# Will this change to a Trainium2 kernel pass its check?

The kernel runs 3 model parts in a row (internvit, dcn, santa) on the 8 cores of one Trainium2 chip. It is written with Tile and Bass and kept as a source tree under src/, which a build step joins into one file. The check builds it, runs it in the instruction-level simulator with the race detector on, and compares the outputs with a reference. The source before the change passes.

## The change

~~~diff
--- a/src/common/flow.py
+++ b/src/common/flow.py
@@ -18,8 +18,8 @@
         self.done, self.lanes, self.section, self.loads = done, lanes, section, {}
         for name, lane in lanes.items():
             setattr(self, name, lane)
-    def load(self, lane, sem, out, in_):
-        lane.eng.dma_start(out=out, in_=in_).then_inc(sem, 16)
+    def load(self, lane, sem, out, in_, **how):
+        lane.eng.dma_start(out=out, in_=in_, **how).then_inc(sem, 16)
         self.loads[sem] = self.loads.get(sem, 0) + 16
         return (sem, self.loads[sem], self.section)
     def finish(self, mark, *tensors):
--- a/src/common/stream.py
+++ b/src/common/stream.py
@@ -16,19 +16,23 @@
             if i == part:
                 return self.slot(key)[:, at : at + a * b].rearrange("p (a b) -> p a b", a=a)
             at += a * b
-    def issue(self, flow, upto, credit=None):
+    def issue(self, flow, upto, credit=None, fine=False):
         flow.sp.wait(credit)
         last = self.keys.index(upto)
         while self.next <= last:
             key = self.keys[self.next]
-            for part, (src, _) in enumerate(self.loads[key]):
-                self.marks[key] = flow.load(flow.sp, self.sems[self.slots[key]], self.view(key, part), src)
+            for part, (src, (a, b)) in enumerate(self.loads[key]):
+                out, sem = self.view(key, part), self.sems[self.slots[key]]
+                if not fine:
+                    self.marks[key] = flow.load(flow.sp, sem, out, src)
+                for i in range(a if fine else 0):
+                    self.marks[key] = flow.load(flow.sp, sem, out[:, i, :], src[:, i, :], max_dma_last_dim=512)
             flow.finish(self.marks[key], self.slot(key))
             self.next += 1
-    def behind_sends(self, flow, upto):
+    def behind_sends(self, flow, upto, **how):
         m = flow.pool.tick(flow.pool.eng.memset(self.beat[:], 0.0))
         flow.finish(m, self.beat)
-        self.issue(flow, upto, m)
+        self.issue(flow, upto, m, **how)
     def ready(self, lane, key):
         lane.wait(self.marks[key])
 
--- a/src/internvit/attend.py
+++ b/src/internvit/attend.py
@@ -22,8 +22,6 @@
         f.dve.wait(m)
         self.free[u] = f.dve.tick(nc.vector.tensor_reduce(v.mneg[:, s % 2, qb, 64:65], buf[:], AX.XY, ALU.max, negate=True))
         self.units += 1
-    def projected(self, f):
-        return (f.pe.sem, f.pe.n, f.pe.section)
     def max_row(self, f, s):
         half, h = STAGES[s]
         v, nc = self.v, self.k.nc
--- a/src/internvit/enter.py
+++ b/src/internvit/enter.py
@@ -6,19 +6,18 @@
 def run(k, v, att):
     pp = k.arena.pp
     with k.flows.section("vit_attention") as f:
-        k.stream.issue(f, "c0")
-        k.spid = k.nc.sync.partition_id()
+        k.stream.issue(f, "down3")
         turn, proj = Turn(k, f, v), Project(k, f, v)
         vbank = [pp[2][:, i, :].rearrange("p (b c) -> p b c", b=4) for i in range(2)]
+        rows_of_bias(k, f, v)
         turn.block(2)
         turn.block(3)
-        rows_of_bias(k, f, v)
         proj.lift()
         xa = [turn.out[i] for i in range(2, 4)]
         k0, q, k1 = pp[1][:, 0, :], pp[1][:, 1, :], pp[3][:, 0, :]
-        proj.heads(1, 0, k0, xa)
         turn.block(4)
         turn.block(5)
+        proj.heads(1, 0, k0, xa)
         proj.heads(0, 0, q, xa)
         turn.block(6)
         turn.block(7)
@@ -33,21 +32,21 @@
         f.pe.wait(proj.spreadable)
         proj.values(0, vbank[0], xa, 0)
         att.max_unit(f, 0, 0, [proj.done[1, 0, 0], proj.done[0, 0, 0], proj.done[1, 1, 0], proj.columns])
+        att.max_unit(f, 0, 1, [turned, proj.copied[1, 1]])
         proj.values(0, vbank[0], xa, 1)
-        att.max_unit(f, 0, 1, [turned, proj.copied[1, 1]])
+        att.max_unit(f, 0, 2)
         proj.values(1, vbank[1], xb, 0)
-        att.max_unit(f, 0, 2)
+        att.max_unit(f, 0, 3)
         proj.values(1, vbank[1], xb, 1)
-        att.max_unit(f, 0, 3)
-        f.pe.wait(proj.done[0, 0, 0], proj.copied[0, 0])
-        proj.heads(0, 1, q, xb)
-        proj.close(0, 1, q)
         att.max_row(f, 0)
         f.pe.wait(proj.done["v", 1], proj.done["v", 0])
-        projected = att.projected(f)
-        att.mixfree = [proj.copied[1, 0], proj.copied[0, 1]]
-        att.ready = {1: [proj.done[1, 0, 1], proj.done[0, 0, 1], proj.done[1, 1, 1]], 2: [proj.done[0, 1, 0]], 3: [proj.done[0, 1, 1]]}
-        att.stage(f, 0, True)
+        att.mixfree = [proj.copied[1, 0], None]
+        att.ready[1] = [proj.done[1, 0, 1], proj.done[0, 0, 1], proj.done[1, 1, 1]]
+        f.pe.wait(proj.done[0, 0, 0], proj.copied[0, 0])
+        half = lambda i: lambda: proj.heads(0, 1, q, xb, range(4 * i, 4 * i + 4))
+        att.stage(f, 0, True, between={5: [half(0)], 6: [half(1), lambda: proj.close(0, 1, q)]})
+        att.mixfree[1] = proj.copied[0, 1]
+        att.ready.update({2: [proj.done[0, 1, 0]], 3: [proj.done[0, 1, 1]]})
         att.stage(f, 1, True, v.mixa)
         att.stage(f, 2, True, v.mixa)
         last = att.read[att.blocks - 1]
@@ -55,8 +54,8 @@
         f.finish(att.exps[att.blocks - 1], pp[2])
         f.finish(att.row[3], v.qa, pp[0], pp[3])
         f.finish(last, pp[1], v.qa, v.ka, v.va, v.pT, k.c.ident)
-        f.finish(projected, v.xnT)
-        f.finish(att.read[0], v.srall, v.lift, k.c.invs, k.c.inv)
+        f.finish(proj.closed[0, 1], v.xnT)
+        f.finish(att.read[8], v.srall, v.lift, k.c.invs, k.c.inv)
         f.finish(proj.done[0, 1, 1], v.rsb, v.raw)
         f.finish(proj.done["v", 1], v.rscol)
         f.finish(proj.const, v.head, v.tail, k.c.rest, k.c.turn)
--- a/src/internvit/half_b.py
+++ b/src/internvit/half_b.py
@@ -16,7 +16,7 @@
 def run(k, v, m, att):
     pp = k.arena.pp
     with k.flows.section("vit_half_b") as f:
-        k.stream.behind_sends(f, "su0")
+        k.stream.behind_sends(f, "c1")
         xt, xb = prepare(k, f, v, m, pp[3][:, 1, :].bitcast(BF16).rearrange("p (k q) -> p k q", k=8))
         a = Half(k, f, v, m, "A", pp[0][:, 1, 0:128], f.dve)
         banks = [pair[:, 0, 0:256].rearrange("p (k q) -> p k q", k=4) for pair in (pp[0], pp[3])]
--- a/src/internvit/ln1.py
+++ b/src/internvit/ln1.py
@@ -14,28 +14,30 @@
     k.nc.scalar.preload_act_table_set(LOG_EXP)
     k.apid = k.nc.scalar.partition_id()
     xl = f.load(f.act, k.sems.own[0], v.xl[:], x[bass.ds(k.apid * P, P), :])
+    issued = f.act.tick(k.nc.scalar.copy(v.mr[:, 2:3], k.c.turn[:]))
+    f.finish(issued, k.c.turn)
     for i, n in enumerate(("g_a", "b_a")):
         f.load(f.act, k.sems.early, v.gb[:, i, :], ins[cfg.N + n].rearrange("(p j) -> p j", p=P))
     for b, n in enumerate("qkv"):
         e = f.load(f.act, k.sems.early, v.brow[0:1, b, :], ins[cfg.N + "b_" + n].rearrange("(o c) -> o c", o=1))
-    issued = f.act.tick(k.nc.scalar.copy(v.mr[:, 2:3], k.c.turn[:]))
-    f.finish(issued, k.c.turn)
     quarter(0)
+    f.sp.wait(issued)
     weights = [f.load(f.sp, k.sems.w[b], v.wraw[:, b], ins[cfg.N + "w_" + n].rearrange("(p j) c -> p j c", p=P)) for b, n in enumerate("qkv")]
     for mark in weights:
         f.finish(mark, v.wraw)
-    f.sp.wait(issued)
     for i in range(1, 4):
         quarter(i)
     f.finish(k.late.load(f, f.sp, k.sems.late), v.pk1)
     return xl, e, weights, issued
 def own_rows(k, v):
-    pairs = k.ins[cfg.N + "x"][0:384, :].rearrange("(n t) c -> t n c", t=2)
     x = k.ins[cfg.N + "x"]
+    pairs = x[0:384, :].rearrange("(n t) c -> t n c", t=2)
+    with k.flows.section("vit_first_loads") as f:
+        k.stream.issue(f, "up0")
     with k.flows.section("vit_own") as f:
-        pid = k.nc.gpsimd.partition_id()
+        k.spid = k.nc.sync.partition_id()
         for at, n, rows in ((0, 24, pairs[1]), (24, 24, pairs[0]), (48, 16, x[384:512, :]), (64, 64, x[512:1024, :])):
-            own = f.load(f.pool, k.sems.own[1], v.xo[at : at + n, :], rows[bass.ds(pid * n, n), :])
+            own = f.load(f.sp, k.sems.own[1], v.xo[at : at + n, :], rows[bass.ds(k.spid * n, n), :])
         f.finish(own, v.xo)
 def padding(k, v):
     with k.flows.section("vit_padding") as f:
@@ -46,12 +48,13 @@
         xl, e, weights, issued = start_loads(k, f, v)
         zeroed = f.dve.tick(nc.vector.memset(v.bsel[:], 0.0))
         f.finish(f.dve.tick(nc.vector.memset(v.lift[:], 0.0)), v.lift)
+        fixed_parts(k, f, v)
         warm(k, pp[1][:, 0, :], 16)
         turn = Turn(k, f, v)
         f.pe.wait(v.loaded[0])
         turn.block(0)
         turn.block(1)
-        warm(k, pp[1][:, 0, :], 24)
+        warm(k, pp[1][:, 0, :], 40)
         f.dve.wait(statistics_of(k, f, v.st6, v.xl, 2, xl))
         m = aggregate(k, f, [v.mr[:, 0:2]], [v.st6[:]])
         f.act.wait(m)
@@ -77,16 +80,15 @@
         f.finish(m, v.sr, v.mr, v.t9, v.lnv, v.xl, v.st6, c.eps6, pp[2])
         f.finish(t, c.ident, c.ones, pp[1])
         scale_weights(f, bsel, *weights)
-        fixed_parts(k, f, v)
         for b, pair in ((0, pp[0]), (1, pp[3])):
             f.finish(turn.out[b], v.xnT, pair)
 def fixed_parts(k, f, v):
-    for part, value, tensors in ((v.va[:, 0, :, 64:128], 1.0, ()), (v.va[:, 1, :, 0:64], 1.0, (v.va,)), (v.mneg[:], 0.0, (v.mneg,))):
+    parts = ((v.va[:, 0, :, 64:128], 1.0, ()), (v.va[:, 1, :, 0:64], 1.0, (v.va,)), (v.mneg[:], 0.0, (v.mneg,)))
+    parts += ((v.ka[64:128, :, :], 1.0, (v.ka,)), (v.qa[64:128, :, :], 0.0, (v.qa,)))
+    for part, value, tensors in parts:
         m = f.pool.tick(k.nc.gpsimd.memset(part, value))
         f.pool.wait(m)
         f.finish(m, *tensors)
-    for t, value in ((v.ka, 1.0), (v.qa, 0.0)):
-        f.finish(f.dve.tick(k.nc.vector.memset(t[64:128, :, :], value)), t)
 class Turn:
     def __init__(self, k, f, v):
         self.k, self.f, self.v = k, f, v
--- a/src/internvit/mlp.py
+++ b/src/internvit/mlp.py
@@ -7,7 +7,7 @@
     nc, pp = k.nc, k.arena.pp
     k.pid = nc.vector.partition_id()
     with k.flows.section("vit_mlp_a") as f:
-        k.stream.behind_sends(f, "sd0")
+        k.stream.behind_sends(f, "su2")
         nc.scalar.preload_act_table_set(GELU)
         b = Half(k, f, v, m, "B", pp[3][:, 1, 0:128], f.dve)
         up = Up(k, f, m, "A")
--- a/src/internvit/qkv.py
+++ b/src/internvit/qkv.py
@@ -23,7 +23,7 @@
         f.finish(m, v.ws, v.wraw, v.gain)
 class Project:
     def __init__(self, k, f, v):
-        self.k, self.f, self.v, self.done, self.copied = k, f, v, {}, {}
+        self.k, self.f, self.v, self.done, self.copied, self.closed = k, f, v, {}, {}, {}
         rows = v.srall[:].rearrange("p r c -> p (r c)")
         self.halves = [rows[:, cfg.HALF * h : cfg.HALF * (h + 1)].rearrange("p (n t) -> p t n", t=2) for h in range(2)]
     def rows(self, half, b):
@@ -59,7 +59,7 @@
         f, v, nc = self.f, self.v, self.k.nc
         s = slice(half * cfg.HALF, (half + 1) * cfg.HALF)
         f.pe.wait(self.const)
-        m = f.pe.tick(nc.tensor.matmul(bank, v.lift[:, P * i : P * (i + 1)], self.halves[half], start=False, stop=True))
+        m = self.closed[i, half] = f.pe.tick(nc.tensor.matmul(bank, v.lift[:, P * i : P * (i + 1)], self.halves[half], start=False, stop=True))
         out, a = (v.qa, v.ka)[i], slice(64, P)
         f.dve.wait(m, self.spreadable)
         self.done[i, half, 0] = f.dve.tick(nc.vector.tensor_mul(out[0:64, 0, s], bank[0:64, :], v.rsb[0:64, half, :]))
--- a/src/santa/mlp.py
+++ b/src/santa/mlp.py
@@ -7,7 +7,7 @@
 def run_up(k, s, b, c):
     pp, nc = k.arena.pp, k.nc
     with k.flows.section("santa_up") as f:
-        k.stream.behind_sends(f, "sd3")
+        k.stream.behind_sends(f, "sd3", fine=True)
         for p in (b, c):
             p.within(f)
         norm = Norm(k, f, s, spread(k, f, s, pp[2], b.evacuate), pp[2])
--- a/src/schedule.py
+++ b/src/schedule.py
@@ -24,8 +24,8 @@
 def internvit(k, line, v, m, d, s, att):
     ln1.statistics(k, v, lambda f, *ready: qkv.scale_weights(k, f, v, *ready))
     line.gather((v.srall[0 : ln1.ROWS], v.sr[0 : ln1.ROWS], "R p c -> S p R c"))
+    ln1.own_rows(k, v)
     enter.run(k, v, att)
-    ln1.own_rows(k, v)
     enter.to_owners(line, v.mixa, v.gotA)
     line.settle()
     half_b.run(k, v, m, att)
@@ -35,6 +35,8 @@
     vmlp.first(k, v, m, lambda f: weights.fold(k, f), lambda f: small_loads(k, f, d, s))
     line.to_sibling(m.hB[:, 1], m.hB[:, 0])
     line.settle()
+    with k.flows.section("vit_load") as f:
+        k.stream.behind_sends(f, "su3", fine=True)
     line.to_sibling(m.gA[:], m.sA[:])
     vmlp.second_up(k, m)
     vmlp.total_a(k, m)
~~~

## Review

The change issues the stream loads up to up0 before enter and gives later issues other end keys, moves own_rows onto the SP queue before enter, and reorders projection work. Which files make up src/, so that the arena and semaphore definitions can be opened?

~~~text
$ wc -l src/*
    1 src/NAME
  206 src/build.py
   35 src/common/arena.py
   37 src/common/consts.py
   70 src/common/exchange.py
   50 src/common/flow.py
   17 src/common/kernel.py
   30 src/common/norm.py
   31 src/common/params.py
   18 src/common/pe.py
   33 src/common/stream.py
    9 src/common/types.py
    7 src/dcn/config.py
   76 src/dcn/cross0.py
   90 src/dcn/cross1.py
   61 src/dcn/finish.py
   12 src/dcn/parts.py
   45 src/dcn/plan.py
   16 src/dcn/rows.py
   22 src/dcn/weights.py
  103 src/internvit/attend.py
   17 src/internvit/config.py
   64 src/internvit/enter.py
   31 src/internvit/feed.py
   41 src/internvit/half_b.py
  109 src/internvit/ln1.py
   94 src/internvit/mlp.py
   53 src/internvit/norm2.py
   68 src/internvit/plan.py
   85 src/internvit/qkv.py
   23 src/main.py
   28 src/outputs.py
    8 src/santa/config.py
   33 src/santa/down.py
   50 src/santa/mlp.py
   29 src/santa/plan.py
   52 src/santa/up.py
   99 src/schedule.py
   34 src/setup.py
 1887 total
~~~

The listing gave src/setup.py at 34 lines. What slots and semaphores does the kernel set up, and in which order are the stream keys listed?

~~~text
$ cat -n src/setup.py | sed -n '1,34p'
1	from types import SimpleNamespace
2	from src.common.params import Pack
3	from src.dcn import config as dcn
4	from src.dcn import plan as dplan
5	from src.dcn.parts import PARTS, Part
6	from src.internvit import config as vit
7	from src.internvit import plan as vplan
8	from src.santa import config as santa
9	from src.santa import plan as splan
10	SLOTS = [*range(19), 0, 12, 9]
11	def setup(k):
12	    sem, ins = k.tc.alloc_semaphore, k.ins
13	    some = lambda name, n: [sem(f"{name}{i}") for i in range(n)]
14	    k.sems = SimpleNamespace(x=some("x", 4), own=some("own", 2), w=some("w", 3), early=sem("early"), late=sem("late"), tail=sem("tail"), rows=sem("rows"))
15	    k.stream.plan(vit.loads(ins) + dcn.loads(ins) + santa.loads(ins), SLOTS)
16	    place, over = k.arena.place, k.arena.over_slots
17	    v, m, d, s = place("vit", vplan.ENTER), place("mlp", vplan.MLP), place("dcn", dplan.PLACES), place("santa", splan.PLACES)
18	    more = [(d, place("dcn2", dplan.LATER)), (d, over("dcn3", dplan.OVER_UP, 2, 4)), (d, over("dcn4", dplan.OVER_C0, 10)), (d, over("dcn5", dplan.OVER_H2, 2, 4)), (d, over("dcn6", dplan.OVER_WO, 1))]
19	    more += [(s, place("santa2", splan.OVER_Y)), (s, over("santa3", splan.OVER_UP, 2, 4))]
20	    more += [(s, over(f"santa_{n}", places, n)) for n, places in splan.OVER_SLOTS.items()]
21	    for layer, tensors in more:
22	        vars(layer).update(vars(tensors))
23	    for n in ("y2a", "y2b", "every2a", "every2b"):
24	        setattr(s, n, [getattr(s, n + i) for i in "01"])
25	    d.parts = [Part(d, *p) for p in PARTS]
26	    s.every0, s.every1 = ({p: getattr(s, n + p) for p in parts} for n, parts in (("every0", "AB"), ("every1", "ABC")))
27	    k.stream.beat = v.beat
28	    v.xs = [getattr(v, f"xs{i}") for i in range(4)]
29	    k.late = Pack(k, vit.LATE, v.pk1, v.cols1, v.cols1b)
30	    k.tail = Pack(k, dcn.COLUMNS + santa.COLUMNS, d.pk2, d.cols2)
31	    return v, m, d, s
32	def arrivals(v, m, d, s):
33	    parts = [getattr(p, n) for n in ("yT", "x1all", "d2got", "stall", "h2all") for p in d.parts]
34	    return [v.srall, v.gotA, v.gotB, *(getattr(m, n + h) for n in "hg" for h in "AB"), *parts, s.st3all, s.yall, *s.every0.values(), *s.every1.values(), s.got0, s.got1, *s.every2a, *s.every2b]
~~~

The listing gave src/schedule.py at 99 lines. In which order do the sections run, and where are the exchanges issued?

~~~text
$ cat -n src/schedule.py | sed -n '1,80p'
1	import concourse.bass as bass
2	from src.common import consts
3	from src.common.types import P
4	from src.dcn import cross0, cross1, finish, weights
5	from src.internvit import enter, half_b, ln1, qkv
6	from src.internvit import mlp as vmlp
7	from src.internvit.attend import Attend
8	from src.outputs import store
9	from src.santa import config as santa
10	from src.santa import mlp as smlp
11	from src.santa.down import reduce
12	from src.setup import arrivals, setup
13	SEMS = 30
14	def run(k):
15	    v, m, d, s = setup(k)
16	    pp, tiles = k.arena.pp, arrivals(v, m, d, s)
17	    att = Attend(k, v, (pp[0], pp[3]), [pp[2][:, i, :] for i in range(2)], [pp[1][:, i, :] for i in range(2)])
18	    ln1.padding(k, v)
19	    consts.make(k)
20	    with k.x.line(SEMS, [t[:] for t in tiles]) as line:
21	        internvit(k, line, v, m, d, s, att)
22	        dcn(k, line, m, d, s)
23	        tokens(k, line, m, d, s)
24	def internvit(k, line, v, m, d, s, att):
25	    ln1.statistics(k, v, lambda f, *ready: qkv.scale_weights(k, f, v, *ready))
26	    line.gather((v.srall[0 : ln1.ROWS], v.sr[0 : ln1.ROWS], "R p c -> S p R c"))
27	    enter.run(k, v, att)
28	    ln1.own_rows(k, v)
29	    enter.to_owners(line, v.mixa, v.gotA)
30	    line.settle()
31	    half_b.run(k, v, m, att)
32	    line.to_sibling(m.hA[:, 1], m.hA[:, 0])
33	    enter.to_owners(line, v.mixb, v.gotB)
34	    line.settle()
35	    vmlp.first(k, v, m, lambda f: weights.fold(k, f), lambda f: small_loads(k, f, d, s))
36	    line.to_sibling(m.hB[:, 1], m.hB[:, 0])
37	    line.settle()
38	    line.to_sibling(m.gA[:], m.sA[:])
39	    vmlp.second_up(k, m)
40	    vmlp.total_a(k, m)
41	    first, *rest = [(p.yT, getattr(m, "y0A" + p.name), "R p j q -> S p R j q") for p in d.parts]
42	    line.gather(first)
43	    line.gather(*rest)
44	def dcn(k, line, m, d, s):
45	    a, b, c = d.parts
46	    x1 = lambda p: line.gather((p.x1all, p.x1h, "R p m c -> S p R m c"))
47	    d2 = lambda p: (p.d2got, p.d2p, "R p s c -> s p R c")
48	    st = lambda p: (p.stall[0 : p.rows], p.st[0 : p.rows], "R p b c -> S p R b c")
49	    h2 = lambda p: (p.h2all, p.h2, "R p c -> S p R c")
50	    cross0.run(k, d, m)
51	    x1(a), line.swap(d2(a)), x1(c)
52	    cross1.run_a(k, d, m)
53	    line.gather(h2(a)), line.gather(st(a)), x1(b)
54	    finish.run_a(k, d, m, s)
55	    line.gather((s.st3all[0 : a.rows], d.st3[0 : a.rows], "R p b c -> S p R b c"))
56	    for i in range(2):
57	        line.gather((s.yall[:, i], d.y1T[:, i], "R p t -> S p R t"))
58	    tokens_sent = line.keep_count()
59	    line.swap(d2(b), d2(c))
60	    others = cross1.others(k, d, m, s)
61	    line.to_sibling(m.gB[:], m.sB[:])
62	    line.settle(tokens_sent)
63	    vmlp.total_b(k, m)
64	    smlp.run_up(k, s, *others)
65	    line.gather(*(tile(p) for tile in (st, h2) for p in (b, c)))
66	def small_loads(k, f, d, s):
67	    b_down = k.ins[santa.N + "b_down"]
68	    weights.load_columns(k, f, d)
69	    own = [(s.bd[:, P * i : P * i + P], b_down[bass.ds(k.spid * P + 1024 * i, P)]) for i in range(2)]
70	    f.finish(weights.load_rows(k, f, d, *own), s.bd)
71	def rows(s, p):
72	    every = s.every1[p.name]
73	    return lambda r: every[0 : p.rows, r], p.y1[0 : p.rows], every
74	def own_rows(s, m, half):
75	    every = s.every0[half]
76	    return lambda r: every[:, r], getattr(m, "y0r" + half)[:], every
77	def tokens(k, line, m, d, s):
78	    a, b, c = d.parts
79	    line.to_first(own_rows(s, m, "A"))
80	    smlp.own_rows(k, s, m)
~~~

Schedule.py lines 24 to 43 place own_rows after enter before the change; setup.py line 10 reuses slots 0, 12 and 9 last. What are the full order and finishes of enter.py that the change reorders?

~~~text
$ cat -n src/internvit/enter.py | sed -n '1,64p'
1	from src.internvit.ln1 import Turn
2	from src.internvit.qkv import Project, rows_of_bias
3	from src.common.types import BF16
4	def to_owners(line, mix, got):
5	    line.swap((got, mix[:].rearrange("p (s q) -> p s q", s=8), "R p s q -> s p R q"))
6	def run(k, v, att):
7	    pp = k.arena.pp
8	    with k.flows.section("vit_attention") as f:
9	        k.stream.issue(f, "c0")
10	        k.spid = k.nc.sync.partition_id()
11	        turn, proj = Turn(k, f, v), Project(k, f, v)
12	        vbank = [pp[2][:, i, :].rearrange("p (b c) -> p b c", b=4) for i in range(2)]
13	        turn.block(2)
14	        turn.block(3)
15	        rows_of_bias(k, f, v)
16	        proj.lift()
17	        xa = [turn.out[i] for i in range(2, 4)]
18	        k0, q, k1 = pp[1][:, 0, :], pp[1][:, 1, :], pp[3][:, 0, :]
19	        proj.heads(1, 0, k0, xa)
20	        turn.block(4)
21	        turn.block(5)
22	        proj.heads(0, 0, q, xa)
23	        turn.block(6)
24	        turn.block(7)
25	        xb = [turn.out[i] for i in range(4, 8)]
26	        f.pe.wait(proj.const, turn.out[6])
27	        proj.inverses([pp[2][:, i, :] for i in range(2)], pp[0][:, 0, :])
28	        proj.close(1, 0, k0)
29	        proj.close(0, 0, q)
30	        proj.heads(1, 1, k1, xb)
31	        proj.close(1, 1, k1)
32	        turned = k.late.turn(f, turn.out[7], pp[3][:, 1, :].bitcast(BF16), f.act)
33	        f.pe.wait(proj.spreadable)
34	        proj.values(0, vbank[0], xa, 0)
35	        att.max_unit(f, 0, 0, [proj.done[1, 0, 0], proj.done[0, 0, 0], proj.done[1, 1, 0], proj.columns])
36	        proj.values(0, vbank[0], xa, 1)
37	        att.max_unit(f, 0, 1, [turned, proj.copied[1, 1]])
38	        proj.values(1, vbank[1], xb, 0)
39	        att.max_unit(f, 0, 2)
40	        proj.values(1, vbank[1], xb, 1)
41	        att.max_unit(f, 0, 3)
42	        f.pe.wait(proj.done[0, 0, 0], proj.copied[0, 0])
43	        proj.heads(0, 1, q, xb)
44	        proj.close(0, 1, q)
45	        att.max_row(f, 0)
46	        f.pe.wait(proj.done["v", 1], proj.done["v", 0])
47	        projected = att.projected(f)
48	        att.mixfree = [proj.copied[1, 0], proj.copied[0, 1]]
49	        att.ready = {1: [proj.done[1, 0, 1], proj.done[0, 0, 1], proj.done[1, 1, 1]], 2: [proj.done[0, 1, 0]], 3: [proj.done[0, 1, 1]]}
50	        att.stage(f, 0, True)
51	        att.stage(f, 1, True, v.mixa)
52	        att.stage(f, 2, True, v.mixa)
53	        last = att.read[att.blocks - 1]
54	        f.finish(att.mixfree[1], v.mixa, v.rc)
55	        f.finish(att.exps[att.blocks - 1], pp[2])
56	        f.finish(att.row[3], v.qa, pp[0], pp[3])
57	        f.finish(last, pp[1], v.qa, v.ka, v.va, v.pT, k.c.ident)
58	        f.finish(projected, v.xnT)
59	        f.finish(att.read[0], v.srall, v.lift, k.c.invs, k.c.inv)
60	        f.finish(proj.done[0, 1, 1], v.rsb, v.raw)
61	        f.finish(proj.done["v", 1], v.rscol)
62	        f.finish(proj.const, v.head, v.tail, k.c.rest, k.c.turn)
63	        f.finish(turned, v.cols1, v.cols1b)
64	        f.finish(att.rowed, v.mneg, v.ws, v.pk1, k.c.neg)
~~~

Enter.py line 43 runs heads(0,1) before stage 0, into q, which line 18 sets to the bank pp[1][:, 1]. The change calls stage with a between argument and uses att.ready as an existing mapping. Does attend.py define those, and which banks and waits does each stage use?

~~~text
$ cat -n src/internvit/attend.py | sed -n '1,80p'
1	from src.internvit import config as cfg
2	from src.common.types import ACT, ALU, AX, P
3	STAGES = [(0, 0), (0, 1), (1, 0), (1, 1)]
4	RING = 4
5	UNITS_AT = (0, 1, 3, 4)
6	class Attend:
7	    def __init__(self, k, v, maxbufs, scorebanks, mixbanks):
8	        self.k, self.v, self.maxbufs, self.scorebanks, self.mixbanks = k, v, maxbufs, scorebanks, mixbanks
9	        self.units, self.free = 0, [None, None]
10	        self.exps, self.summed = {}, {}
11	        self.blocks, self.read = 0, {}
12	        self.row, self.mixfree, self.ready = {}, [None, None], {}
13	    def max_unit(self, f, s, qb, after=()):
14	        half, h = STAGES[s]
15	        v, nc = self.v, self.k.nc
16	        u = self.units % 2
17	        buf, q = self.maxbufs[u], half * cfg.HALF + qb * P
18	        f.pe.wait(self.free[u], *after)
19	        for j in range(2):
20	            ins = nc.tensor.matmul(buf[:, j, :], v.qa[:, h, q : q + P], v.ka[:, h, 512 * j : 512 * j + 512], start=True, stop=True)
21	        m = f.pe.tick(ins)
22	        f.dve.wait(m)
23	        self.free[u] = f.dve.tick(nc.vector.tensor_reduce(v.mneg[:, s % 2, qb, 64:65], buf[:], AX.XY, ALU.max, negate=True))
24	        self.units += 1
25	    def projected(self, f):
26	        return (f.pe.sem, f.pe.n, f.pe.section)
27	    def max_row(self, f, s):
28	        half, h = STAGES[s]
29	        v, nc = self.v, self.k.nc
30	        u = self.units % 2
31	        buf = self.maxbufs[u][:, 0, :]
32	        f.pe.wait(self.free[u], self.free[1 - u])
33	        for qb in range(4):
34	            ins = nc.tensor.matmul(buf[0:72, qb * P : (qb + 1) * P], v.mneg[:, s % 2, qb, :], self.k.c.ident[:], start=True, stop=True)
35	        m = self.rowed = f.pe.tick(ins)
36	        f.dve.wait(m)
37	        self.free[u] = self.row[s] = f.dve.tick(nc.vector.tensor_copy(v.qa[64:65, h, half * cfg.HALF : (half + 1) * cfg.HALF], buf[64:65, 0:512]))
38	        self.units += 1
39	    def score(self, f, s, kb):
40	        half, h = STAGES[s]
41	        v, nc = self.v, self.k.nc
42	        n = self.blocks
43	        f.pe.wait(self.row[s], self.exps.get(n - 2))
44	        bank = self.scorebanks[n % 2]
45	        m = f.pe.tick(nc.tensor.matmul(bank, v.ka[:, h, kb * P : (kb + 1) * P], v.qa[:, h, half * cfg.HALF : (half + 1) * cfg.HALF], start=True, stop=True))
46	        f.act.wait(m, self.read.get(n - RING))
47	        self.exps[n] = f.act.tick(nc.scalar.activation(v.pT[:, n % RING, :], bank, ACT.Exp, scale=cfg.SCALE))
48	        self.blocks += 1
49	    def mix(self, f, s, kb):
50	        h = STAGES[s][1]
51	        v, nc = self.v, self.k.nc
52	        n = self.blocks - 1 - (self.last - kb)
53	        f.pe.wait(self.exps[n], self.mixfree[s % 2] if kb == 0 else None)
54	        self.read[n] = f.pe.tick(nc.tensor.matmul(self.mixbanks[s % 2], v.va[:, h, kb, :], v.pT[:, n % RING, :], start=kb == 0, stop=kb == 7))
55	    def invert(self, f, s, step):
56	        h = STAGES[s][1]
57	        v, nc = self.v, self.k.nc
58	        a, z = slice(64 * h, 64 * h + 64), slice(64 - 64 * h, P - 64 * h)
59	        rc = v.rc[a, :]
60	        if step == 0:
61	            f.act.wait(self.summed[s])
62	            self.log = f.act.tick(nc.scalar.activation(rc, self.mixbanks[s % 2][z, :], ACT.Ln))
63	        else:
64	            f.act.wait(self.log)
65	            self.inverse = f.act.tick(nc.scalar.activation(rc, rc, ACT.Exp, scale=-1.0))
66	    def divide(self, f, s, out):
67	        h = STAGES[s][1]
68	        v, nc = self.v, self.k.nc
69	        a = slice(64 * h, 64 * h + 64)
70	        f.dve.wait(self.inverse, self.summed[s])
71	        halves = lambda ap: ap.rearrange("p (t n) -> p t n", t=2)
72	        mix, rc = halves(self.mixbanks[s % 2][a, :]), halves(v.rc[a, :])
73	        if STAGES[s][0]:
74	            pieces = [(out[a, :].rearrange("p (n t) -> p t n", t=2), lambda ap: ap)]
75	        else:
76	            cores = out[a, :].rearrange("p (s q) -> p s q", s=8)
77	            by_core = lambda t: lambda ap: ap[:, t, 0:192].rearrange("p (s q) -> p s q", s=8)
78	            rest = lambda ap: ap[:, :, 192:256].rearrange("p t (s q) -> p s q t", s=8)
79	            pieces = [(cores[:, :, 0:24], by_core(1)), (cores[:, :, 24:48], by_core(0))]
80	            pieces.append((cores[:, :, 48:64].rearrange("p s (q t) -> p s q t", t=2), rest))
~~~

Attend.py line 12 defines mixfree and ready, and lines 54 and 44 use mixbanks and scorebanks, which schedule.py line 17 puts on pp[1] and pp[2]. The first 80 lines stop inside divide. How does stage take between, and where does it use ready, max_unit and mixfree?

~~~text
$ cat -n src/internvit/attend.py | sed -n '81,103p'
81	        for to, part in pieces:
82	            ins = nc.vector.tensor_mul(to, part(mix), part(rc))
83	        self.mixfree[s % 2] = f.dve.tick(ins)
84	    def stage(self, f, s, ahead, before=None, between=None, late=0):
85	        if before is not None:
86	            self.invert(f, s - 1, 0)
87	        for kb in range(cfg.KB):
88	            self.last = kb
89	            self.score(f, s, kb)
90	            if before is not None and kb == 0:
91	                self.invert(f, s - 1, 1)
92	            if ahead and kb in UNITS_AT:
93	                self.max_unit(f, s + 1, UNITS_AT.index(kb), self.ready.get(s + 1, ()))
94	            if before is not None and kb == late:
95	                self.divide(f, s - 1, before)
96	            for work in (between or {}).get(kb, ()):
97	                work()
98	            if kb == cfg.KB - 1 and ahead:
99	                self.max_row(f, s + 1)
100	            if kb:
101	                self.mix(f, s, kb - 1)
102	        self.mix(f, s, cfg.KB - 1)
103	        self.summed[s] = self.read[self.blocks - 1]
~~~

Attend.py lines 96 and 97 run the between work after the units of kb 0, 1, 3 and 4 and before the mix of kb minus one, so halves at kb 5 and 6 come before max_row at kb 7. Which banks, waits and ticks do heads, close, rows_of_bias and values in qkv.py have, and does heads accept a range?

~~~text
$ cat -n src/internvit/qkv.py | sed -n '1,80p'
1	from src.internvit import config as cfg
2	from src.internvit.ln1 import ROWS
3	from src.common.pe import accumulate
4	from src.common.types import ACT, ALU, P
5	def lift_rows(k):
6	    return k.arena.pp[2][0:ROWS, 1, 0:384]
7	def rows_of_bias(k, f, v):
8	    nc, c, out = k.nc, k.c, lift_rows(k)
9	    for j in range(cfg.KB):
10	        nc.tensor.matmul(out, v.bsel[:, j, :], v.wraw[:, :, j, :], start=j == 0, stop=False)
11	    m = f.pe.tick(nc.tensor.matmul(out, c.pos[0:1, :], v.brow[0:1, :, :], start=False, stop=False))
12	    f.finish(m, v.wraw, v.bsel, v.brow, c.pos)
13	def scale_weights(k, f, v, bsel, *weights):
14	    nc = k.nc
15	    f.act.wait(bsel, *weights)
16	    f.dve.wait(bsel, *weights)
17	    for j in range(cfg.KB):
18	        if j < 2:
19	            a = nc.scalar.activation(v.ws[:, :, j, :], v.wraw[:, :, j, :], ACT.Identity, scale=v.gain[:, j : j + 1])
20	        else:
21	            d = nc.vector.tensor_scalar(v.ws[:, :, j, :], v.wraw[:, :, j, :], v.gain[:, j : j + 1], None, ALU.mult)
22	    for m in (f.act.tick(a), f.dve.tick(d)):
23	        f.finish(m, v.ws, v.wraw, v.gain)
24	class Project:
25	    def __init__(self, k, f, v):
26	        self.k, self.f, self.v, self.done, self.copied = k, f, v, {}, {}
27	        rows = v.srall[:].rearrange("p r c -> p (r c)")
28	        self.halves = [rows[:, cfg.HALF * h : cfg.HALF * (h + 1)].rearrange("p (n t) -> p t n", t=2) for h in range(2)]
29	    def rows(self, half, b):
30	        return self.halves[half][:, b // 2, P * (b % 2) : P * (b % 2) + P]
31	    def lift(self):
32	        f, v, nc, c, out = self.f, self.v, self.k.nc, self.k.c, lift_rows(self.k)
33	        for j in range(cfg.KB):
34	            ins = nc.tensor.matmul(out, c.neg[:], v.ws[:, :, j, :], start=False, stop=j == cfg.KB - 1)
35	        m = f.pe.tick(ins)
36	        f.dve.wait(m)
37	        nc.vector.tensor_copy(v.head[0:ROWS, :], out)
38	        m = f.dve.tick(nc.vector.tensor_scalar(v.tail[0:ROWS, :], out, c.rest[0:ROWS, :], None, ALU.mult))
39	        f.dve.wait(m)
40	        self.const = f.dve.tick(nc.vector.scalar_tensor_tensor(v.lift[0:ROWS, :], v.head[0:ROWS, :], c.turn[0:ROWS, :], v.tail[0:ROWS, :], ALU.mult, ALU.add))
41	    def inverses(self, banks, columns):
42	        f, v, nc, c = self.f, self.v, self.k.nc, self.k.c
43	        for half in range(2):
44	            m = f.pe.tick(nc.tensor.matmul(banks[half], c.invs[:], self.halves[half], start=True, stop=True))
45	            f.act.wait(m)
46	            self.spreadable = f.act.tick(nc.scalar.copy(v.rsb[:, half, :], banks[half]))
47	        for b in range(8):
48	            ins = nc.tensor.matmul(columns[:, b : b + 1], self.rows(b // 4, b % 4), c.inv[:], start=True, stop=True)
49	        m = f.pe.tick(ins)
50	        f.dve.wait(m)
51	        self.columns = f.dve.tick(nc.vector.tensor_copy(v.rscol[:], columns[:, 0:8]))
52	    def heads(self, i, half, bank, xt, blocks=range(cfg.KB)):
53	        f, v, nc = self.f, self.v, self.k.nc
54	        s = slice(half * cfg.HALF, (half + 1) * cfg.HALF)
55	        f.pe.wait(*xt)
56	        for j in blocks:
57	            nc.tensor.matmul(bank, v.ws[:, i, j, :], v.xnT[:, j, s], start=j == 0, stop=False)
58	    def close(self, i, half, bank):
59	        f, v, nc = self.f, self.v, self.k.nc
60	        s = slice(half * cfg.HALF, (half + 1) * cfg.HALF)
61	        f.pe.wait(self.const)
62	        m = f.pe.tick(nc.tensor.matmul(bank, v.lift[:, P * i : P * (i + 1)], self.halves[half], start=False, stop=True))
63	        out, a = (v.qa, v.ka)[i], slice(64, P)
64	        f.dve.wait(m, self.spreadable)
65	        self.done[i, half, 0] = f.dve.tick(nc.vector.tensor_mul(out[0:64, 0, s], bank[0:64, :], v.rsb[0:64, half, :]))
66	        f.act.wait(m)
67	        raw = v.raw[a, 2 * half + i, :]
68	        self.copied[i, half] = f.act.tick(nc.scalar.copy(raw, bank[a, :]))
69	        f.pool.wait(self.copied[i, half], self.spreadable)
70	        self.done[i, half, 1] = f.pool.tick(nc.gpsimd.tensor_tensor(out[0:64, 1, s], raw, v.rsb[a, half, :], ALU.mult))
71	    def values(self, half, bank, xt, part):
72	        f, v, nc = self.f, self.v, self.k.nc
73	        f.pe.wait(*xt, self.const)
74	        for b in (2 * part, 2 * part + 1):
75	            p = half * 4 + b
76	            terms = [(v.xnT[:, j, p * P : (p + 1) * P], v.ws[:, 2, j, :]) for j in range(cfg.KB)]
77	            ins = accumulate(self.k, bank[:, b, :], terms + [(self.rows(half, b), v.lift[:, 2 * P :])])
78	        m = f.pe.tick(ins)
79	        if part:
80	            f.act.wait(m, self.columns)
~~~

The read lines show heads with a blocks range. Where does ENTER place its tensors?

~~~text
$ cat -n src/internvit/plan.py | sed -n '1,68p'
1	from src.common.types import BF16, F32
2	ENTER = {
3	    "xnT": ([8, 1024], BF16, 0),
4	    **{f"xs{i}": ([2, 1024], BF16, 16384 + 4096 * i) for i in range(4)},
5	    "raw": ([4, 512], F32, 16384),
6	    "rsb": ([2, 512], F32, 32768),
7	    "xl": ([1024], BF16, 36864),
8	    "pT": ([4, 512], BF16, 81920),
9	    "rc": ([512], F32, 86016),
10	    "wraw": ([3, 8, 128], BF16, 38912),
11	    "ws": ([3, 8, 128], BF16, 45056),
12	    "qa": ([2, 1024], BF16, 51200),
13	    "ka": ([2, 1024], BF16, 55296),
14	    "va": ([2, 8, 128], BF16, 59392),
15	    "srall": ([8, 128], BF16, 63488),
16	    "mixa": ([512], BF16, 63488),
17	    "mixb": ([512], BF16, 64512),
18	    "gotA": ([8, 64], BF16, 65536),
19	    "gotB": ([8, 64], BF16, 66560),
20	    "xo": ([1024], BF16, 67584),
21	    "xb": ([8, 128], F32, 69632),
22	    "lift": ([384], BF16, 69632),
23	    "head": ([384], BF16, 70400),
24	    "tail": ([384], F32, 71168),
25	    "sr": ([128], BF16, 72704),
26	    "bsel": ([8, 9], BF16, 72960),
27	    "rscol": ([8], F32, 73120),
28	    "lnv": ([1], F32, 73152),
29	    "t9": ([3, 3], BF16, 73184),
30	    "pk1": ([128], BF16, 73984),
31	    "gain": ([8], F32, 74496),
32	    "gb": ([2, 8], BF16, 74592),
33	    "cols1": ([64], F32, 74656),
34	    "cols1b": ([64], BF16, 74912),
35	    "brow": ([3, 128], BF16, 75168),
36	    "st6": ([2, 6], F32, 76000),
37	    "mr": ([3], F32, 76064),
38	    "mneg": ([2, 4, 72], BF16, 76512),
39	    "beat": ([1], F32, 76128),
40	}
41	MLP = {
42	    "hA": ([2, 8, 64], BF16, 79872),
43	    "xhA": ([8, 64], BF16, 49152),
44	    "xhB": ([8, 64], BF16, 82944),
45	    "sqA": ([8, 64], BF16, 50176),
46	    "sqB": ([8, 64], BF16, 84992),
47	    "rsA": ([64], F32, 73728),
48	    "rsB": ([64], F32, 86272),
49	    "x2A": ([8, 64], F32, 40960),
50	    "cA": ([8, 64], F32, 43008),
51	    "x2B": ([8, 64], F32, 45056),
52	    "cB": ([8, 64], F32, 47104),
53	    "sA": ([8, 64], BF16, 49152),
54	    "sB": ([8, 64], BF16, 50176),
55	    "hid": ([16, 128], BF16, 51200),
56	    "y0AA": ([8, 24], BF16, 59392),
57	    "y0AB": ([8, 24], BF16, 59776),
58	    "y0AC": ([8, 16], BF16, 60160),
59	    "y0A": ([8, 64], BF16, 60416),
60	    "y0rA": ([512], BF16, 61440),
61	    "y0B": ([8, 64], BF16, 60416),
62	    "y0rB": ([512], BF16, 59392),
63	    "hB": ([2, 8, 64], BF16, 67584),
64	    "ob": ([8], F32, 77664),
65	    "db": ([8], F32, 77696),
66	    "gA": ([8, 64], BF16, 77824),
67	    "gB": ([8, 64], BF16, 57344),
68	}
~~~

plan.py placed ENTER with xo at 67584. Where does arena.py place the ring slots, and which bytes do place and over_slots share with them?

~~~text
$ cat -n src/common/arena.py | sed -n '1,35p'
1	from types import SimpleNamespace
2	from concourse import mybir
3	from src.common.types import BF16, F32, P
4	SLOTS, SLOT_BYTES = 15, 8192
5	CONST_BYTES = 1536
6	LATE_SLOTS, LATE_AT = 4, 8192
7	RING_AT = 0
8	CONST_AT = RING_AT + SLOTS * SLOT_BYTES
9	WORK_AT = CONST_AT + CONST_BYTES
10	WORK_BYTES = 86 * 1024
11	TOTAL = WORK_AT + WORK_BYTES
12	SIZE = {F32: 4, BF16: 2}
13	class Arena:
14	    def __init__(self, nc, stack):
15	        self.nc = nc
16	        base = -(-nc.sbuf_base // 32) * 32
17	        stack.enter_context(nc.sbuf_tensor("arena", [P, TOTAL + 32], mybir.dt.uint8))
18	        assert base + TOTAL <= nc.sbuf_usable_end
19	        self.base = base
20	        self.ring = [self._at(f"ring{i}", [SLOT_BYTES // 2], BF16, RING_AT + i * SLOT_BYTES) for i in range(SLOTS)]
21	        self.ring += [self._at(f"ring{SLOTS + i}", [SLOT_BYTES // 2], BF16, WORK_AT + LATE_AT + i * SLOT_BYTES) for i in range(LATE_SLOTS)]
22	        self.pp = [nc.alloc_psum_tensor(f"pp{i}", [P, 2, 512], F32) for i in range(4)]
23	    def over_slots(self, layer, places, slot, n=1):
24	        return self.place(layer, places, RING_AT + slot * SLOT_BYTES, n * SLOT_BYTES)
25	    def _at(self, name, free, dtype, offset):
26	        return self.nc.alloc_sbuf_tensor_at(name, [P, *free], dtype, offset=self.base + offset)
27	    def place(self, layer, places, area=WORK_AT, limit=WORK_BYTES):
28	        out = SimpleNamespace()
29	        for name, (free, dtype, offset) in places.items():
30	            size = SIZE[dtype]
31	            for n in free:
32	                size *= n
33	            assert offset % 32 == 0 and offset + size <= limit, (layer, name, offset, size)
34	            setattr(out, name, self._at(f"{layer}_{name}", free, dtype, area + offset))
35	        return out
~~~

Arena line 21 puts slots 15 to 18 at WORK 8192 upward, over xnT, raw, xs, rsb, xl and wraw. Which lines in src/santa define the su and sd keys, their shapes, and the sections which view or release their slots?

~~~text
$ grep -rnE 'loads|rows = |out \+?=|su|sd|view\(|slot\(|ready\(|OVER_|section' src/santa
src/santa/down.py:5:    w = [k.stream.view(f"sd{j}") for j in range(4)]
src/santa/down.py:18:    with k.flows.section(f"santa_reduce{i}") as f:
src/santa/config.py:5:def loads(ins):
src/santa/config.py:6:    rows = lambda n: ins[N + n].rearrange("(k p) c -> p k c", p=128)
src/santa/config.py:7:    out = [(f"su{j}", [(rows("w_up")[:, 4 * j : 4 * j + 4, :], (4, 1024))]) for j in range(4)]
src/santa/config.py:8:    return out + [(f"sd{j}", [(rows("w_down")[:, 2 * j : 2 * j + 2, :], (2, 2048))]) for j in range(4)]
src/santa/mlp.py:9:    with k.flows.section("santa_up") as f:
src/santa/mlp.py:10:        k.stream.behind_sends(f, "sd3")
src/santa/mlp.py:25:        f.finish(c.summed, pp[3])
src/santa/mlp.py:26:        f.finish(done, s.h, *(k.stream.slot(f"su{j}") for j in range(4)))
src/santa/mlp.py:29:    with k.flows.section("vit_rows") as f:
src/santa/mlp.py:33:    with k.flows.section(f"santa_down{i}") as f:
src/santa/mlp.py:34:        z, out = down(k, f, s, i, [pp[j // 2][:, j % 2, :] for j in range(4)])
src/santa/mlp.py:37:        f.finish(z, s.hid, *(k.stream.slot(f"sd{j}") for j in range(4)))
src/santa/mlp.py:40:    with k.flows.section("santa_tokens") as f:
src/santa/plan.py:13:OVER_Y = {"every0A": ([8, 512], BF16, 0)}
src/santa/plan.py:14:OVER_UP = {
src/santa/plan.py:23:OVER_SLOTS = {
src/santa/up.py:23:        m = f.dve.tick(nc.vector.tensor_tensor(t, s.yall[:, j % 2, j // 2, :], self.rows[:, 0, 0:192], ALU.subtract))
src/santa/up.py:30:    w = [k.stream.view(f"su{j}") for j in range(4)]
src/santa/up.py:51:            out = f.act.tick(nc.scalar.activation(s.hid[:, m, :], banks[bank][:, m % 2, 0:192], ACT.Gelu_apprx_tanh, bias=k.tail.col(cfg.N + "b_up", m)))
~~~

The santa grep gives the order su0 to su3, sd0 to sd3, with slots up to 18, then 0, 12, 9. vit_load writes beat at 76128 while dcn data may live. Which dcn tensors lie at those bytes or under slot 17?

~~~text
$ cat -n src/dcn/plan.py | sed -n '1,45p'
1	from src.common.types import BF16, F32
2	PER = {"A": 24, "B": 24, "C": 16}
3	def parts(name, shape, dtype, *at):
4	    return {name + p: (shape(per, per // 16 + per // 24), dtype, a) for (p, per), a in zip(PER.items(), at, strict=True)}
5	PLACES = {
6	    **parts("yT", lambda n, b: [8, 8, n], BF16, 0, 3072, 6144),
7	    **parts("own", lambda n, b: [2, 8 * n], BF16, 55296, 56064, 56832),
8	    **parts("x1", lambda n, b: [2, 8 * n], F32, 57344, 63488, 62464),
9	    **parts("x1h", lambda n, b: [2, 8 * n], BF16, 65536, 66304, 67072),
10	    **parts("h1", lambda n, b: [2, 8 * n], BF16, 67584, 68352, 44544),
11	    "gn": ([256], BF16, 69632),
12	    "bn": ([256], BF16, 70144),
13	    "bd3": ([256], BF16, 70656),
14	    "pk2": ([128], BF16, 72192),
15	    "cols2": ([47], F32, 72448),
16	    **parts("stall", lambda n, b: [8, b, 6], F32, 76512, 76896, 73152),
17	    "st3": ([2, 6], F32, 77280),
18	    **parts("st", lambda n, b: [b, 6], F32, 77376, 77440, 77344),
19	    **parts("mv", lambda n, b: [b, 2], F32, 77504, 77536, 77632),
20	    **parts("rs", lambda n, b: [b], F32, 77568, 77600, 77792),
21	    "bc0": ([2], F32, 77728),
22	    "d2gotA": ([8, 192], BF16, 77824),
23	    "x1allA": ([8, 2, 192], BF16, 81920),
24	}
25	OVER_UP = {
26	    "x1allB": ([8, 2, 192], BF16, 0),
27	    "h2allA": ([8, 192], BF16, 10240),
28	    "h2allC": ([8, 128], BF16, 13312),
29	    "d2gotB": ([8, 192], BF16, 16384),
30	    "d2gotC": ([8, 128], BF16, 19456),
31	    **parts("d2p", lambda n, b: [8, 8 * n], BF16, 21504, 24576, 27648),
32	}
33	OVER_WO = {"x1allC": ([8, 2, 128], BF16, 0)}
34	OVER_H2 = {"h2allB": ([8, 192], BF16, 10240)}
35	OVER_C0 = {
36	    **parts("x2", lambda n, b: [2, 8 * n], F32, 0, 1536, 3072),
37	    "xpA": ([2, 256], F32, 4096),
38	    "xpB": ([2, 256], F32, 6144),
39	}
40	LATER = {
41	    **parts("y1", lambda n, b: [b, 256], BF16, 40960, 41984, 43008),
42	    **parts("h2", lambda n, b: [8 * n], BF16, 43520, 43904, 44288),
43	    "xpC": ([1, 256], F32, 63488),
44	    "y1T": ([2, 192], BF16, 71168),
45	}
~~~

Which santa tensors lie at those bytes, or over the slots that are loaded at another time by the change?

~~~text
$ cat -n src/santa/plan.py | sed -n '1,29p'
1	from src.common.types import BF16, F32
2	PLACES = {
3	    "part0": ([8, 192], BF16, 51200),
4	    "part1": ([8, 192], BF16, 54272),
5	    "y2a0": ([128], BF16, 57344),
6	    "y2a1": ([128], BF16, 57600),
7	    "y2b0": ([128], BF16, 57856),
8	    "y2b1": ([128], BF16, 58112),
9	    "bd": ([256], BF16, 72640),
10	    "hid": ([8, 192], BF16, 77824),
11	    "yall": ([2, 8, 192], BF16, 81920),
12	}
13	OVER_Y = {"every0A": ([8, 512], BF16, 0)}
14	OVER_UP = {
15	    "every1B": ([8, 2, 256], BF16, 0),
16	    "every1C": ([8, 1, 256], BF16, 16384),
17	    "tt": ([4, 192], F32, 21504),
18	    "st3all": ([8, 2, 6], F32, 29696),
19	    "mv": ([2, 2], F32, 30080),
20	    "rs": ([2], F32, 30112),
21	    "res": ([2, 192], BF16, 30144),
22	}
23	OVER_SLOTS = {
24	    6: {"got0": ([8, 192], BF16, 0), "got1": ([8, 192], BF16, 3072)},
25	    7: {"every0B": ([8, 512], BF16, 0)},
26	    8: {"h": ([16, 192], BF16, 0)},
27	    11: {"every1A": ([2, 2048], BF16, 0)},
28	    1: {f"every2{h}{i}": ([8, 128], BF16, 2048 * (2 * "ab".index(h) + i)) for h in "ab" for i in range(2)},
29	}
~~~

No dcn or santa place lies on beat at 76128 or inside WORK 8192 to 40960. The unit of max_dma_last_dim and any split of dma_start stay unread, an open point weighed as small. values lines 81 to 85, main.py, half_b.py and consts.py were not read either. Which result does the check give for the changed kernel?

## Verdict

1. The change spreads stream loads over other sections, moves own_rows to SP, moves the ka and qa fills of fixed_parts from DVE to Pool and puts heads(0,1) into stage 0.
2. Bank pp[1][:, 1]: the old copies are waited for before stage 0; stage 0 mixes in pp[1][:, 0]. Stage 1's mix waits copied[0,1]; its score waits row[1] (attend.py line 43), a DVE tick after done[0,1,0]. Closed.
3. srall shares 63488 with mixa: divide waits summed[0] (line 70), a PE tick after the close. read[8] follows that close, so srall and lift finish truly; closed[0,1] follows the last xnT read. Closed.
4. pp[0], pp[2], pp[3]: inverses waits const and out[6]; values waits spreadable; unit 1 waits turned and copied[1,1]. Closed.
5. Slots: su3 goes to slot 17, WORK 24576 to 32768, where no dcn or santa place lies. beat at 76128 is clear of stall at 76512. Closed.
6. The heaviest risk is the fine loads: each slice of a part adds 16 and the mark is the total, but the handling of max_dma_last_dim was not read. Open, likely harmless.

Forecast: passes.

## The check

~~~text
tile_stack_internvit_dcn_santa.py: 37 modules, 1724 lines
Relative error of output 0 in the simulator: 2.665e-03
Relative error of output 1 in the simulator: 4.486e-03
Relative error of output 2 in the simulator: 5.108e-03
1 passed
~~~

## What the pass rests on

The check passed with relative errors up to 5.108e-03. The close of the moved heads(0,1) ends in done[0,1,1] on Pool, for which PE waits only through att.ready[3] in the lines read. Which lines of src/internvit wait on done, ready or the pool lane, so that a second path would show?

~~~text
$ grep -rnE 'done\[|\.ready|pool|mixfree' src/internvit
src/internvit/feed.py:15:        self.done[g] = f.pe.tick(ins)
src/internvit/feed.py:18:        f.act.wait(self.done[g])
src/internvit/mlp.py:32:        f.finish(up.done[3], m.hA, *(k.stream.slot(f"up{j}") for j in range(4)))
src/internvit/mlp.py:49:        f.finish(up.done[3], m.hB, *(k.stream.slot(f"up{j}") for j in range(4)))
src/internvit/mlp.py:91:        t = f.pool.tick(add(m.cB[:], m.cB[:], m.x2B[:], ALU.add))
src/internvit/mlp.py:93:        f.pool.wait(t)
src/internvit/mlp.py:94:        f.finish(f.pool.tick(add(m.y0B[:], m.cB[:], m.gB[:], ALU.add)), m.cB, m.gB, m.y0B)
src/internvit/half_b.py:33:        f.finish(att.mixfree[1], v.mixb, v.rc, pp[1])
src/internvit/enter.py:34:        att.max_unit(f, 0, 0, [proj.done[1, 0, 0], proj.done[0, 0, 0], proj.done[1, 1, 0], proj.columns])
src/internvit/enter.py:42:        f.pe.wait(proj.done["v", 1], proj.done["v", 0])
src/internvit/enter.py:43:        att.mixfree = [proj.copied[1, 0], None]
src/internvit/enter.py:44:        att.ready[1] = [proj.done[1, 0, 1], proj.done[0, 0, 1], proj.done[1, 1, 1]]
src/internvit/enter.py:45:        f.pe.wait(proj.done[0, 0, 0], proj.copied[0, 0])
src/internvit/enter.py:48:        att.mixfree[1] = proj.copied[0, 1]
src/internvit/enter.py:49:        att.ready.update({2: [proj.done[0, 1, 0]], 3: [proj.done[0, 1, 1]]})
src/internvit/enter.py:53:        f.finish(att.mixfree[1], v.mixa, v.rc)
src/internvit/enter.py:59:        f.finish(proj.done[0, 1, 1], v.rsb, v.raw)
src/internvit/enter.py:60:        f.finish(proj.done["v", 1], v.rscol)
src/internvit/attend.py:12:        self.row, self.mixfree, self.ready = {}, [None, None], {}
src/internvit/attend.py:51:        f.pe.wait(self.exps[n], self.mixfree[s % 2] if kb == 0 else None)
src/internvit/attend.py:81:        self.mixfree[s % 2] = f.dve.tick(ins)
src/internvit/attend.py:91:                self.max_unit(f, s + 1, UNITS_AT.index(kb), self.ready.get(s + 1, ()))
src/internvit/qkv.py:65:        self.done[i, half, 0] = f.dve.tick(nc.vector.tensor_mul(out[0:64, 0, s], bank[0:64, :], v.rsb[0:64, half, :]))
src/internvit/qkv.py:69:        f.pool.wait(self.copied[i, half], self.spreadable)
src/internvit/qkv.py:70:        self.done[i, half, 1] = f.pool.tick(nc.gpsimd.tensor_tensor(out[0:64, 1, s], raw, v.rsb[a, half, :], ALU.mult))
src/internvit/qkv.py:85:            self.done["v", half] = f.act.tick(ins)
src/internvit/ln1.py:89:        m = f.pool.tick(k.nc.gpsimd.memset(part, value))
src/internvit/ln1.py:90:        f.pool.wait(m)
~~~

What do lines 71 to 85 of qkv.py do at the end of values, and does PE, ACT or DVE wait on Pool there?

~~~text
$ cat -n src/internvit/qkv.py | sed -n '58,85p'
58	    def close(self, i, half, bank):
59	        f, v, nc = self.f, self.v, self.k.nc
60	        s = slice(half * cfg.HALF, (half + 1) * cfg.HALF)
61	        f.pe.wait(self.const)
62	        m = self.closed[i, half] = f.pe.tick(nc.tensor.matmul(bank, v.lift[:, P * i : P * (i + 1)], self.halves[half], start=False, stop=True))
63	        out, a = (v.qa, v.ka)[i], slice(64, P)
64	        f.dve.wait(m, self.spreadable)
65	        self.done[i, half, 0] = f.dve.tick(nc.vector.tensor_mul(out[0:64, 0, s], bank[0:64, :], v.rsb[0:64, half, :]))
66	        f.act.wait(m)
67	        raw = v.raw[a, 2 * half + i, :]
68	        self.copied[i, half] = f.act.tick(nc.scalar.copy(raw, bank[a, :]))
69	        f.pool.wait(self.copied[i, half], self.spreadable)
70	        self.done[i, half, 1] = f.pool.tick(nc.gpsimd.tensor_tensor(out[0:64, 1, s], raw, v.rsb[a, half, :], ALU.mult))
71	    def values(self, half, bank, xt, part):
72	        f, v, nc = self.f, self.v, self.k.nc
73	        f.pe.wait(*xt, self.const)
74	        for b in (2 * part, 2 * part + 1):
75	            p = half * 4 + b
76	            terms = [(v.xnT[:, j, p * P : (p + 1) * P], v.ws[:, 2, j, :]) for j in range(cfg.KB)]
77	            ins = accumulate(self.k, bank[:, b, :], terms + [(self.rows(half, b), v.lift[:, 2 * P :])])
78	        m = f.pe.tick(ins)
79	        if part:
80	            f.act.wait(m, self.columns)
81	            for b in range(4 * half, 4 * half + 4):
82	                for h in range(cfg.HEADS):
83	                    c = slice(64 * h, 64 * h + 64)
84	                    ins = nc.scalar.activation(v.va[:, h, b, c], bank[:, b % 4, c], ACT.Identity, scale=v.rscol[:, b : b + 1])
85	            self.done["v", half] = f.act.tick(ins)
~~~

The lines read show done[0,1,1] ticked on Pool at qkv.py line 70, and values ends on ACT without Pool; ready[3] is the one PE wait seen for it. Does removing key 3 from the update at enter.py line 49 leave the query columns of stage 3 unordered?

The change moves heads(0,1) and its close into stage 0, so its last product, done[0,1,1], comes later: Pool writes v.qa[0:64, 1] of half 1 at qkv.py line 70. In stage 2, max_unit(3) makes PE read those columns (attend.py line 20), guarded by ready[3] set at enter.py line 49. The ready[1] waits cover earlier Pool ticks, and the later row and exps waits are on DVE and ACT, which do not wait for that product in the lines read. Without key 3 the race detector should find the Pool write and PE read of v.qa unordered.

~~~diff
--- a/src/internvit/enter.py
+++ b/src/internvit/enter.py
@@ -46,7 +46,7 @@
         half = lambda i: lambda: proj.heads(0, 1, q, xb, range(4 * i, 4 * i + 4))
         att.stage(f, 0, True, between={5: [half(0)], 6: [half(1), lambda: proj.close(0, 1, q)]})
         att.mixfree[1] = proj.copied[0, 1]
-        att.ready.update({2: [proj.done[0, 1, 0]], 3: [proj.done[0, 1, 1]]})
+        att.ready.update({2: [proj.done[0, 1, 0]]})
         att.stage(f, 1, True, v.mixa)
         att.stage(f, 2, True, v.mixa)
         last = att.read[att.blocks - 1]
~~~

A data race is likely: the detector should report RaceCondition on vit_qa, between the Pool tensor_tensor that writes the second head's half 1 and a PE matmul of max_unit in stage 2 of section vit_attention.

~~~text
tile_stack_internvit_dcn_santa.py: 37 modules, 1724 lines
E   concourse.bass_interp.WorkerRaceCondition: Worker process crashed during simulation: 1 (exit code 1), 2 (exit code 1), 3 (exit code 1), 4 (exit code 1), 5 (exit code 1), 6 (exit code 1), 7 (exit code 1), 8 (exit code 1)
E   Worker 1 raised bass_rust.RaceCondition: Single-core race (core 0)
E   READ(timed_kernel/vit_qa_127) without proper synchronization with prior op WRITE(timed_kernel/vit_qa_127) which is Pool instruction #17, but this READ is only synchronized with Pool instructions through #16.
E   Prior Instruction I-857 :  PL TensorTensor wait:S[act2]>=25 out=[dt.bfloat16@timed_kernel/vit_qa_127_set+1536:[[2048, 64], [1, 512]]] in=[dt.float32@timed_kernel/vit_raw_120_set+132096:[[2048, 64], [1, 512]], dt.float32@timed_kernel/vit_rsb_121_set+66048:[[1024, 64], [1, 512]]] op=AluOpType.mult  update:S[pool]++1 layer=timed_kernel
E   Current Instruction I-958 :  PE Matmult out=[dt.float32@pp3_set:[[1024, 128], [1, 512]]] in=[dt.bfloat16@timed_kernel/vit_ka_128_set+1024:[[2048, 128], [1, 512]], dt.bfloat16@timed_kernel/vit_qa_127_set+1536:[[2048, 128], [1, 128]]] start_tensor_calc=True stop_tensor_calc=True tile_size=(128, 128) tile_position=(0, 0)  layer=timed_kernel
E   Prior WRITE AP: PhysicalAccessPattern(ap=[[2048, 64], [1, 512]], offset=1536, dtype=dt.bfloat16, dynamic_ap_info=None, memref='timed_kernel/vit_qa_127', memsetref='timed_kernel/vit_qa_127_set', shape_register=None, bass_ap=None)
E   Current READ AP: PhysicalAccessPattern(ap=[[2048, 128], [1, 128]], offset=1536, dtype=dt.bfloat16, dynamic_ap_info=None, memref='timed_kernel/vit_qa_127', memsetref='timed_kernel/vit_qa_127_set', shape_register=None, bass_ap=None)
E   Shadow view of prior WRITE:495
E   Shadow view of current READ:533
E   Prior Instruction Traceback:
E     File "test_sim_stack_internvit_dcn_santa.py", line 1161, in test_tile_stack_internvit_dcn_santa
E       _rtest()
E     File "test_sim_stack_internvit_dcn_santa.py", line 867, in test_tile_stack_internvit_dcn_santa
E       _ret = tile_stack_internvit_dcn_santa_kernel(tc, ins, outs)
E     File "src/main.py:23, in tile_stack_internvit_dcn_santa_kernel
E       schedule__run(k)
E     File "src/schedule.py:21, in schedule__run
E       schedule__internvit(k, line, v, m, d, s, att)
E     File "src/schedule.py:28, in schedule__internvit
E       internvit_enter__run(k, v, att)
E     File "src/internvit/enter.py:47, in internvit_enter__run
E       att.stage(f, 0, True, between={5: [half(0)], 6: [half(1), lambda: proj.close(0, 1, q)]})
E     File "src/internvit/attend.py:95, in stage
E       work()
E     File "src/internvit/enter.py:47, in <lambda>
E       att.stage(f, 0, True, between={5: [half(0)], 6: [half(1), lambda: proj.close(0, 1, q)]})
E     File "src/internvit/qkv.py:70, in close
E       self.done[i, half, 1] = f.pool.tick(nc.gpsimd.tensor_tensor(out[0:64, 1, s], raw, v.rsb[a, half, :], common_types__ALU.mult))
E   Current Instruction Traceback:
E     File "test_sim_stack_internvit_dcn_santa.py", line 1161, in test_tile_stack_internvit_dcn_santa
E       _rtest()
E     File "test_sim_stack_internvit_dcn_santa.py", line 867, in test_tile_stack_internvit_dcn_santa
E       _ret = tile_stack_internvit_dcn_santa_kernel(tc, ins, outs)
E     File "src/main.py:23, in tile_stack_internvit_dcn_santa_kernel
E       schedule__run(k)
E     File "src/schedule.py:21, in schedule__run
E       schedule__internvit(k, line, v, m, d, s, att)
E     File "src/schedule.py:28, in schedule__internvit
E       internvit_enter__run(k, v, att)
E     File "src/internvit/enter.py:51, in internvit_enter__run
...
E     File "src/internvit/attend.py:20, in max_unit
E       ins = nc.tensor.matmul(buf[:, j, :], v.qa[:, h, q : q + common_types__P], v.ka[:, h, 512 * j : 512 * j + 512], start=True, stop=True)
E   caused by RuntimeError: in instruction I-958: OpDebugInfo(OpDebugInfoData { op_name: None, tensorizer_id: None, filename: Some("tile_stack_internvit_dcn_santa.py"), lineno: Some(265), bass_funcname: Some("internvit_attend__Attend.max_unit"), kernel_name: Some("test_tile_stack_internvit_dcn_santa:timed_kernel"), 
E   (The other workers' errors are in this exception's `raised`, and on stderr.)
1 failed
~~~

## Why

The change moves heads(0,1) and its close into stage 0 of src/internvit/enter.py. close still ends with a Pool product into v.qa, marked done[0,1,1] on semaphore pool; enter.py line 49 puts that mark into att.ready[3], and in stage 2 PE waits for it in max_unit before its matmuls read those columns. With only key 3 removed, the run failed with RaceCondition on vit_qa: the PE read was synchronized with Pool through instruction 16, while the write was instruction 17. The changed kernel passed with that wait. The runs do not isolate the moved loads, own_rows, fixed_parts, the changed finish marks or the finer loads.

In these runs, PE's read of the v.qa columns written by that Pool product held with done[0,1,1] in ready[3], before and after the change, and raced when the changed kernel lost it.

Read before the verdict: src/setup.py:1-34, src/schedule.py:1-80, src/internvit/enter.py:1-64, src/internvit/attend.py:1-80, src/internvit/attend.py:81-103, src/internvit/qkv.py:1-80, src/internvit/plan.py:1-68, src/common/arena.py:1-35, src/dcn/plan.py:1-45, src/santa/plan.py:1-29.
